# Will this change to a Trainium2 kernel pass its check?

The kernel runs 3 model parts in a row (whispe, codegen350, persimmon) on the 8 cores of one Trainium2 chip. It is written with Tile and Bass and kept as a source tree under src/, which a build step joins into one file. The check builds it, runs it in the instruction-level simulator with the race detector on, and compares the outputs with a reference. The source before the change passes.

## The change

~~~diff
--- a/src/persimmon/down.py
+++ b/src/persimmon/down.py
@@ -1,15 +1,16 @@
 from src.common.finish import send_partial
 from src.persimmon.config import FIRST_COLUMN, TILES
 BANKS = (4, 6, 0, 2)
-def run(k):
+TURNS = [(j, half) for half in range(2) for j in range(TILES)]
+def run(k, turns):
     jobs = []
-    for turn in range(2 * TILES):
-        j, half = divmod(turn, 2)
+    for turn in turns:
+        j, half = TURNS[turn]
         cols = slice(1024 * half, 1024 * (half + 1))
         pairs = [(k["p.hid"][:, m, :], k[f"p.wdn{m // 2}"][:, m % 2, cols]) for m in range(8)]
         jobs.append((BANKS[turn], pairs, j, k.take(f"p.part{turn}")))
     k.pipeline.run("p_down", [k["p.hid"], *(k[f"p.wdn{i}"] for i in range(4))], jobs)
-    for turn in range(2 * TILES):
+    for turn in turns:
         at = FIRST_COLUMN + 1024 * turn
         send_partial(k, k["e.got"][:, at : at + 1024], k[f"p.part{turn}"][:])
 
--- a/src/persimmon/finish.py
+++ b/src/persimmon/finish.py
@@ -4,13 +4,12 @@
 from src.persimmon.config import FIRST, FIRST_COLUMN, ROWS, TILES
 def load(k, group):
     row(k, "p.bdn", k.ins["persimmon_b_down"], group)
-def run(k):
-    y = k.take("p.y")
-    for half in range(2):
-        cols, pair = slice(1024 * half, 1024 * (half + 1)), k.banks.pair("p_sum", 4 + 2 * half)
-        parts = [(FIRST + i, partial(k, "e.got", FIRST_COLUMN + 2048 * i + 1024 * half, 1024)) for i in range(TILES)]
-        reduce_rows(k, pair, parts, ROWS, "p.bdn", (k["c.y"],), cols.start)
-        copy_rows(k, y[:, cols], pair, ROWS)
-        collect(k, k[f"e.p{half}"], y[ROWS, cols])
-        store(k, k[f"e.p{half}"], k.outs[2][:, cols], 0, TILES)
+def run(k, half):
+    y = k.live.get("p.y") or k.take("p.y")
+    cols, pair = slice(1024 * half, 1024 * (half + 1)), k.banks.pair("p_sum", 4 + 2 * half)
+    parts = [(FIRST + i, partial(k, "e.got", FIRST_COLUMN + 1024 * (TILES * half + i), 1024)) for i in range(TILES)]
+    reduce_rows(k, pair, parts, ROWS, "p.bdn", (k["c.y"],), cols.start)
+    copy_rows(k, y[:, cols], pair, ROWS)
+    collect(k, k[f"e.p{half}"], y[ROWS, cols])
+    store(k, k[f"e.p{half}"], k.outs[2][:, cols], 0, TILES)
 
--- a/src/schedule.py
+++ b/src/schedule.py
@@ -64,6 +64,7 @@
     w_attend.run(k)
     k.consts.selectors()
     c_rotary.tables(k)
+    p_norm.widen(k)
     w_out.prepare(k)
     fold = p_fold.Fold(k, 6)
     fold.step(4)
@@ -77,12 +78,11 @@
     w_out.measure(k, w.TRAIL)
     w_up.start(k, w.LEAD, "e.h0", 2, 2).run()
     k.take("p.scaled")
-    p_norm.widen(k)
-    fold_weights(k, range(2))
     w_out.send(k, w.TRAIL, 2, "e.h1", "w.hl1")
     w_out.keep(k, w.TRAIL)
     k.stream.run_behind(p_plan.DOWN_LOADS[:2], k["w.arrived0"])
     w_down.run(k, LEAD, (0, 2, 4, 0))
+    fold_weights(k, range(2))
     for j in LEAD:
         w_down.send(k, j)
     trail = w_up.start(k, w.TRAIL, "e.h1", 2, 4)
@@ -106,6 +106,7 @@
     for j in TRAIL:
         w_down.send(k, j, k["c.arrived"])
     w_hand.to_rank0(k, w.LEAD)
+    w_hand.to_output(k, w.LEAD, LEAD)
     lead, trail = c_up.start(k, c.LEAD, 0), c_up.start(k, c.TRAIL, 2)
     lead.step(4)
     c_qkv.turns(k, 3, lambda: lead.step(10))
@@ -138,10 +139,11 @@
     c_hand.total(k, c.TRAIL, C_TRAIL, 6)
     c_hand.store(k, c.TRAIL)
     c_hand.to_rank0(k, c.TRAIL)
-    w_hand.to_output(k, w.LEAD, LEAD, k["p.arrived"])
     w_hand.to_output(k, w.TRAIL, TRAIL, k["p.arrived"])
     c_hand.to_output(k, c.LEAD, C_LEAD, k["p.arrived"])
     c_hand.to_output(k, c.TRAIL, C_TRAIL)
-    p_down.run(k)
-    p_finish.run(k)
+    p_down.run(k, range(3))
+    p_finish.run(k, 0)
+    p_down.run(k, range(3, 4))
+    p_finish.run(k, 1)
 
~~~

## Review

The diff reorders calls in src/schedule.py: p_norm.widen, fold_weights, w_hand.to_output and a split p_down and p_finish. Around the first three of these hunks, what stands between the old and the new place of p_norm.widen and fold_weights, and which takes and waits lie there?

~~~text
$ cat -n src/schedule.py | sed -n '40,119p'
40	    group = []
41	    w_norm.load(k)
42	    for one in (w_qkv.load, w_out.load, w_hand.load, c_norm.load, c_hand.load, p_finish.load):
43	        one(k, group)
44	    k.nc.scalar.preload_act_table_set(EXP_SET)
45	    k.stream.run(w_plan.LOADS[:3])
46	    k.stream.small(k.nc.sync, group)
47	    k.stream.run(w_plan.LOADS[3:] + c_plan.LOADS)
48	    for one in (w_up.load, c_up.load, p_up.load):
49	        one(k)
50	    w_attend.prepare(k)
51	    k.take_rows("w.xl", w.MINE)
52	    k.consts.late()
53	def fold_weights(k, blocks):
54	    for fb in blocks:
55	        p_fold.weights(k, fb)
56	def nothing():
57	    pass
58	def run(k):
59	    w_norm.run(k, w_qkv.Projections(k).step)
60	    k.stream.run(p_plan.UP_LOADS)
61	    k.local_rows(k["w.xl"], k.ins["whispe_x"], w.TILES)
62	    c_rotary.load(k)
63	    p_norm.load(k)
64	    w_attend.run(k)
65	    k.consts.selectors()
66	    c_rotary.tables(k)
67	    w_out.prepare(k)
68	    fold = p_fold.Fold(k, 6)
69	    fold.step(4)
70	    w_out.project(k, w.LEAD, 2)
71	    fold.step(10)
72	    w_out.measure(k, w.LEAD)
73	    w_out.send(k, w.LEAD, 4, "e.h0", "w.hl0")
74	    w_out.keep(k, w.LEAD)
75	    w_out.project(k, w.TRAIL, 0)
76	    fold.step(10)
77	    w_out.measure(k, w.TRAIL)
78	    w_up.start(k, w.LEAD, "e.h0", 2, 2).run()
79	    k.take("p.scaled")
80	    p_norm.widen(k)
81	    fold_weights(k, range(2))
82	    w_out.send(k, w.TRAIL, 2, "e.h1", "w.hl1")
83	    w_out.keep(k, w.TRAIL)
84	    k.stream.run_behind(p_plan.DOWN_LOADS[:2], k["w.arrived0"])
85	    w_down.run(k, LEAD, (0, 2, 4, 0))
86	    for j in LEAD:
87	        w_down.send(k, j)
88	    trail = w_up.start(k, w.TRAIL, "e.h1", 2, 4)
89	    trail.step(32)
90	    fold_weights(k, range(2, 6))
91	    trail.store()
92	    k.nc.scalar.preload_act_table_set(EXP_SET)
93	    k.take_rows("w.y", w.MINE)
94	    w_hand.total(k, w.LEAD, LEAD, 0)
95	    c_norm.norm(k)
96	    w_down.run(k, TRAIL, (2, 4))
97	    c_norm.send(k, 2)
98	    fold_weights(k, range(6, 8))
99	    w_hand.store(k, w.LEAD)
100	    c_attend.prepare(k)
101	    k.take_rows("c.y", c.MINE.stop)
102	    fold.step(8)
103	    warm(k, 5, 14)
104	    c_qkv.project(k, 3)
105	    k.stream.run_behind(p_plan.DOWN_LOADS[2:], k["c.arrived"])
106	    for j in TRAIL:
107	        w_down.send(k, j, k["c.arrived"])
108	    w_hand.to_rank0(k, w.LEAD)
109	    lead, trail = c_up.start(k, c.LEAD, 0), c_up.start(k, c.TRAIL, 2)
110	    lead.step(4)
111	    c_qkv.turns(k, 3, lambda: lead.step(10))
112	    c_qkv.values(k, 5)
113	    fold.turn(5)
114	    c_attend.maxima(k, 1, lambda: lead.step(4))
115	    lead.step(32)
116	    c_attend.weights(k, 1, lambda: trail.step(6))
117	    c_attend.values(k, 1)
118	    trail.step(32)
119	    lead.store()
~~~

The lines show p_norm.widen moving from line 80, after k.take("p.scaled") and w_up.start at 78, to before w_out.prepare at 67, and fold_weights(range(2)) moving past w_out.send at 82, run_behind at 84 and w_down.run at 85. The hunks in src/persimmon/down.py and the moved p_down tiles depend on where p. tiles lie. Which tiles does src/persimmon/plan.py, named by p_plan at line 60, place, at which offsets and with whom?

~~~text
$ cat -n src/persimmon/plan.py | sed -n '1,70p'
1	from src.common.arena import Buffer
2	from src.common.stream import Load, whole
3	from src.common.types import AXES, BF16, F32
4	SHARDS = {"persimmon_w_up": (None, AXES), "persimmon_b_up": (AXES,), "persimmon_w_down": (AXES, None)}
5	WEIGHTS = [
6	    *(Buffer(f"p.wup{i}", (128, 4, 1024), BF16, "w.qkv", "p.up") for i in range(4)),
7	    *(Buffer(f"p.wdn{i}", (128, 2, 2048), BF16, ("w.up", "c.qkv")[i // 2], "p.down") for i in range(4)),
8	]
9	WORK = [
10	    Buffer("p.z", (64, 1024), BF16, "p.norm", "p.norm"),
11	    Buffer("p.zl", (128, 8, 32), BF16, "p.norm", "p.up"),
12	    Buffer("p.row", (1, 1024), F32, "c.qkv", "c.qkv"),
13	    Buffer("p.scaled", (128, 2, 1024), BF16, "w.up", "c.norm"),
14	    Buffer("p.relu", (128, 2, 256), F32, "p.up", "p.up"),
15	    Buffer("p.hid", (128, 8, 256), BF16, "p.up", "p.down"),
16	    *(Buffer(f"p.part{i}", (128, 1024), BF16, "p.down", "p.finish") for i in range(4)),
17	    Buffer("p.y", (64, 2048), BF16, "p.finish", "p.finish"),
18	]
19	def _up(i):
20	    half, first = i // 2, 4 * (i % 2)
21	    def source(ins):
22	        rows = ins["persimmon_w_up"].rearrange("(h p k) n -> h p k n", h=2, k=8)
23	        return rows[half][:, first : first + 4, :]
24	    return Load(f"p.wup{i}", whole, source)
25	def _down(i):
26	    return Load(f"p.wdn{i}", whole, lambda ins: ins["persimmon_w_down"].rearrange("(m p) n -> p m n", p=128)[:, 2 * i : 2 * i + 2, :])
27	UP_LOADS = [_up(i) for i in range(4)]
28	DOWN_LOADS = [_down(i) for i in range(4)]
~~~

Lines 9-17 give each tile a first and last phase rather than an offset: p.y and p.part{i} share p.finish, p.zl runs from p.norm to p.up. Buffer is imported from src.common.arena. How does that file place tiles, and does it tolerate p.part3 taken after p.y?

~~~text
$ cat -n src/common/arena.py | sed -n '1,70p'
1	from dataclasses import dataclass
2	from concourse import mybir
3	ALIGN = 64
4	LIMIT = 190 * 1024
5	@dataclass(frozen=True)
6	class Buffer:
7	    name: str
8	    shape: tuple
9	    dtype: object
10	    born: str
11	    dies: str
12	    @property
13	    def size(self):
14	        n = 4 if self.dtype == mybir.dt.float32 else 2
15	        for d in self.shape[1:]:
16	            n *= d
17	        return -(-n // ALIGN) * ALIGN
18	def pack(buffers, stages):
19	    at = {s: i for i, s in enumerate(stages)}
20	    placed, where = [], {}
21	    for b in buffers:
22	        lo, hi = at[b.born], at[b.dies]
23	        assert lo <= hi, f"{b.name} dies before it is born"
24	        busy = sorted((o, o + s) for o, s, l, h in placed if l <= hi and lo <= h)
25	        spot = 0
26	        for start, end in busy:
27	            if start - spot >= b.size:
28	                break
29	            spot = max(spot, end)
30	        assert spot + b.size <= LIMIT, f"{b.name}: no room at {spot} for {b.size} bytes"
31	        assert b.name not in where, f"{b.name} is listed twice"
32	        placed.append((spot, b.size, lo, hi))
33	        where[b.name] = spot
34	    return where
35	class Arena:
36	    def __init__(self, pool, buffers, stages):
37	        self.pool = pool
38	        self.buffers = {b.name: b for b in buffers}
39	        self.where = pack(buffers, stages)
40	    def take(self, name):
41	        b = self.buffers[name]
42	        return self.pool.tile(list(b.shape), b.dtype, offset=self.where[name], name=name.replace(".", "_"))
~~~

The phases of src/persimmon/plan.py lines 10-17 need an order. Where in src/ are the phase names p.norm, p.down and p.finish listed, and which tiles start or end in the phases p.down and p.finish?

~~~text
$ grep -rnE '"p\.(finish|down|norm|up)"|"p\.(y|zl?|scaled|row)"|PHASES' src
src/schedule.py:30:    "c.attend", "c.up", "c.down", "w.last", "c.hand", "p.norm", "c.late", "p.up", "p.down", "p.finish", "end",
src/schedule.py:79:    k.take("p.scaled")
src/persimmon/norm_in.py:14:    RowNorm(k, k[f"c.total{ROWS.start}"], ROWS).write(k.take("p.z"))
src/persimmon/norm_in.py:16:    own, to = k.take("p.zl"), hidden(k, "e.h1", 32)
src/persimmon/norm_in.py:17:    turn_rows(k, "p_turn", bank, own, k["p.z"], ROWS, lambda half: k.exchange.gather_blocks(to, own[:], half))
src/persimmon/plan.py:6:    *(Buffer(f"p.wup{i}", (128, 4, 1024), BF16, "w.qkv", "p.up") for i in range(4)),
src/persimmon/plan.py:7:    *(Buffer(f"p.wdn{i}", (128, 2, 2048), BF16, ("w.up", "c.qkv")[i // 2], "p.down") for i in range(4)),
src/persimmon/plan.py:10:    Buffer("p.z", (64, 1024), BF16, "p.norm", "p.norm"),
src/persimmon/plan.py:11:    Buffer("p.zl", (128, 8, 32), BF16, "p.norm", "p.up"),
src/persimmon/plan.py:12:    Buffer("p.row", (1, 1024), F32, "c.qkv", "c.qkv"),
src/persimmon/plan.py:13:    Buffer("p.scaled", (128, 2, 1024), BF16, "w.up", "c.norm"),
src/persimmon/plan.py:14:    Buffer("p.relu", (128, 2, 256), F32, "p.up", "p.up"),
src/persimmon/plan.py:15:    Buffer("p.hid", (128, 8, 256), BF16, "p.up", "p.down"),
src/persimmon/plan.py:16:    *(Buffer(f"p.part{i}", (128, 1024), BF16, "p.down", "p.finish") for i in range(4)),
src/persimmon/plan.py:17:    Buffer("p.y", (64, 2048), BF16, "p.finish", "p.finish"),
src/persimmon/fold.py:23:        k, nc, row = self.k, self.k.nc, self.k.take("p.row")
src/persimmon/fold.py:34:    one, two, part = block(k, 0, fb), block(k, 1, fb), k["p.scaled"]
src/persimmon/finish.py:8:    y = k.take("p.y")
src/codegen350/plan.py:33:    Buffer("c.y", (128, 1024), BF16, "w.late", "p.finish"),
~~~

In src/common/arena.py lines 18-34 give static offsets by stage overlap, and line 42 opens a pool tile there at take time; p.part3 and p.y overlap in stages, so they get disjoint bytes. The schedule.py lines list p.up, p.down, p.finish in that order. The grep shows widen's file as likely src/persimmon/norm_in.py. What does p_norm.widen write, on which engine, and into which tile?

~~~text
$ cat -n src/persimmon/norm_in.py | sed -n '1,40p'
1	from src.common.landing import hidden
2	from src.common.norms import RowNorm
3	from src.common.transpose import BLOCKS, turn_rows
4	from src.common.types import BF16, F32, PARTS
5	from src.persimmon.config import ROWS
6	def load(k):
7	    for x in ("g", "b"):
8	        t = k.live[f"p.{x}m"] = k.small.tile([PARTS, 2, BLOCKS], BF16, name=f"p_{x}m", bufs=1)
9	        k.nc.sync.dma_start(out=t[:], in_=k.ins[f"persimmon_{x}_m"].rearrange("(h p k) -> p h k", h=2, k=BLOCKS))
10	    k.live["p.gm32"] = k.small.tile([PARTS, 2, BLOCKS], F32, name="p_gm32", bufs=1)
11	def widen(k):
12	    k.nc.scalar.copy(out=k["p.gm32"][:], in_=k["p.gm"][:])
13	def norm(k):
14	    RowNorm(k, k[f"c.total{ROWS.start}"], ROWS).write(k.take("p.z"))
15	def send(k, bank):
16	    own, to = k.take("p.zl"), hidden(k, "e.h1", 32)
17	    turn_rows(k, "p_turn", bank, own, k["p.z"], ROWS, lambda half: k.exchange.gather_blocks(to, own[:], half))
~~~

widen at lines 11-12 copies p.gm to p.gm32 on nc.scalar, both in k.small with bufs=1, and p.gm is loaded by line 9 called at schedule.py line 63, before the new place of widen. p.gm32's readers are not shown yet. What do fold.weights and Fold.step in src/persimmon/fold.py read and write, and in which order do they hold against the moved fold_weights(range(2))?

~~~text
$ cat -n src/persimmon/fold.py | sed -n '1,60p'
1	from src.common.types import ACT, ALU, F32, PARTS
2	BLOCKS, HALVES = 8, 2
3	def block(k, half, fb):
4	    return k[f"p.wup{2 * half + fb // 4}"][:, fb % 4, :]
5	class Fold:
6	    def __init__(self, k, bank):
7	        self.k, self.row = k, k.banks.pair("p_row", bank)
8	        self.products = self._products()
9	    def _products(self):
10	        k, last = self.k, HALVES * BLOCKS - 1
11	        for i in range(last + 1):
12	            half, fb = divmod(i, BLOCKS)
13	            for n, ps in enumerate(self.row):
14	                k.nc.tensor.matmul(
15	                    ps[:1, 0, :], lhsT=k["p.bm"][:, half, fb : fb + 1], rhs=block(k, half, fb)[:, 512 * n : 512 * (n + 1)],
16	                    start=i == 0, stop=i == last,
17	                )
18	                yield
19	    def step(self, count):
20	        for _ in range(count):
21	            next(self.products, None)
22	    def turn(self, bank):
23	        k, nc, row = self.k, self.k.nc, self.k.take("p.row")
24	        for n, ps in enumerate(self.row):
25	            nc.scalar.copy(out=row[:, 512 * n : 512 * (n + 1)], in_=ps[:1, 0, :])
26	        ps = k.banks.f32("p_column", bank)
27	        for m in range(BLOCKS):
28	            nc.tensor.matmul(
29	                ps[:, 0, m : m + 1], lhsT=row[:, PARTS * m : PARTS * (m + 1)], rhs=k.consts.one[:], start=True, stop=True
30	            )
31	        k.live["p.bias"] = k.small.tile([PARTS, BLOCKS], F32, name="p_bias", bufs=1)
32	        nc.vector.tensor_tensor(out=k["p.bias"][:], in0=ps[:, 0, :BLOCKS], in1=k["p.bup"][:], op=ALU.add)
33	def weights(k, fb):
34	    one, two, part = block(k, 0, fb), block(k, 1, fb), k["p.scaled"]
35	    gains = [k["p.gm32"][:, half, fb : fb + 1] for half in range(HALVES)]
36	    k.nc.scalar.activation(out=part[:, fb % 2, :], in_=two, func=ACT.Copy, scale=gains[1])
37	    k.nc.vector.scalar_tensor_tensor(out=one, in0=one, scalar=gains[0], in1=part[:, fb % 2, :], op0=ALU.mult, op1=ALU.add)
~~~

fold.py line 37 overwrites p.wup half 0, which Fold reads in its first 16 matmuls; schedule.py lines 69, 71 and 76 give 4 + 10 + 10 = 24, so that hazard is closed, and lines 36-37 read p.gm32 after widen. By plan.py lines 7, 15, 17, p.y is born in p.finish while p.wdn and p.hid die in p.down, yet turn 3 now follows p.y. Which Buffer declarations exist in src/, to compute the offsets?

~~~text
$ grep -rnE 'Buffer\(|Arena\(|[.]take\(self|def take' src
src/main.py:15:    Buffer("k.ident", (128, 128), BF16, "start", "end"),
src/main.py:16:    Buffer("k.select", (128, 6, 96), BF16, "start", "end"),
src/main.py:17:    Buffer("k.swap", (128, 128), BF16, "start", "end"),
src/main.py:18:    Buffer("k.mask_q", (128, 128), BF16, "start", "end"),
src/main.py:19:    Buffer("k.mask_k", (128, 128), BF16, "start", "end"),
src/main.py:20:    Buffer("k.ones", (128, 512), BF16, "start", "end"),
src/main.py:21:    Buffer("k.rows", ROWS_SHAPE, BF16, "start", "end"),
src/main.py:27:        k = Kit(tc, tc.nc, ins, outs, Arena(sbuf, schedule.buffers(TABLES), schedule.STAGES), Banks(psum), small)
src/common/landing.py:4:    Buffer("e.mix", (128, 768), BF16, "start", "end"),
src/common/landing.py:5:    Buffer("e.h0", (128, 4096), BF16, "start", "end"),
src/common/landing.py:6:    Buffer("e.h1", (128, 2048), BF16, "start", "end"),
src/common/landing.py:7:    Buffer("e.got", (128, 6144), BF16, "start", "end"),
src/common/kit.py:16:    def take(self, name):
src/common/kit.py:19:    def take_rows(self, name, used):
src/common/arena.py:40:    def take(self, name):
src/whispe/plan.py:10:    Buffer("w.wq", (128, 8, 128), BF16, "start", "w.qkv"),
src/whispe/plan.py:11:    Buffer("w.wk", (128, 8, 128), BF16, "start", "w.qkv"),
src/whispe/plan.py:12:    Buffer("w.wv", (128, 8, 128), BF16, "start", "w.attend"),
src/whispe/plan.py:13:    Buffer("w.wo", (128, 8, 1024), BF16, "start", "w.out"),
src/whispe/plan.py:14:    Buffer("w.wup", (128, 8, 512), BF16, "start", "w.late"),
src/whispe/plan.py:15:    Buffer("w.wdn", (128, 4, 1024), BF16, "start", "w.late"),
src/whispe/plan.py:18:    Buffer("w.x", (128, 6, 1024), BF16, "start", "w.norm"),
src/whispe/plan.py:19:    Buffer("w.xl", (128, 1024), BF16, "start", "w.out"),
src/whispe/plan.py:20:    Buffer("w.junk", (128, 1024), BF16, "start", "w.norm"),
src/whispe/plan.py:21:    Buffer("w.h", (128, 8, 768), BF16, "w.norm", "w.attend"),
src/whispe/plan.py:22:    Buffer("w.q", (128, 2, 768), BF16, "start", "w.attend"),
src/whispe/plan.py:23:    Buffer("w.k", (128, 2, 768), BF16, "start", "w.attend"),
src/whispe/plan.py:24:    Buffer("w.v", (128, 2, 6, 128), BF16, "start", "w.attend"),
src/whispe/plan.py:25:    Buffer("w.p", (128, 2, 2, 6, 256), BF16, "w.attend", "w.attend"),
src/whispe/plan.py:26:    Buffer("w.mix", (128, 768), BF16, "w.attend", "w.out"),
src/whispe/plan.py:27:    Buffer("w.hi", (128, 1024), BF16, "w.out", "w.last"),
src/whispe/plan.py:28:    Buffer("w.lo", (128, 1024), BF16, "w.out", "w.last"),
src/whispe/plan.py:29:    Buffer("w.z", (96, 1024), BF16, "w.out", "w.out"),
src/whispe/plan.py:30:    Buffer("w.hl0", (128, 8, 64), BF16, "w.out", "w.late"),
src/whispe/plan.py:31:    Buffer("w.hl1", (128, 8, 32), BF16, "w.out", "w.late"),
src/whispe/plan.py:32:    Buffer("w.hid", (128, 4, 768), BF16, "w.up", "w.late"),
src/whispe/plan.py:33:    *(Buffer(f"w.part{j}", (128, 1024), BF16, "w.down", "w.late") for j in range(6)),
src/whispe/plan.py:34:    Buffer("w.y", (128, 1024), BF16, "w.hand", "c.late"),
src/persimmon/plan.py:6:    *(Buffer(f"p.wup{i}", (128, 4, 1024), BF16, "w.qkv", "p.up") for i in range(4)),
src/persimmon/plan.py:7:    *(Buffer(f"p.wdn{i}", (128, 2, 2048), BF16, ("w.up", "c.qkv")[i // 2], "p.down") for i in range(4)),
(70 lines in all)
~~~

The listing stopped at 40 of 70 lines, but it shows src/main.py line 27 packing schedule.buffers(TABLES) with schedule.STAGES, and e. and k. buffers that live from start to end. Offsets depend on the order of that list. In which order does src/schedule.py list the buffers, and how are the stages ordered?

~~~text
$ cat -n src/schedule.py | sed -n '18,39p'
18	from src.persimmon import plan as p_plan
19	from src.whispe import attend as w_attend
20	from src.whispe import config as w
21	from src.whispe import ffn_down as w_down
22	from src.whispe import ffn_up as w_up
23	from src.whispe import hand_over as w_hand
24	from src.whispe import norm_in as w_norm
25	from src.whispe import out_proj as w_out
26	from src.whispe import plan as w_plan
27	from src.whispe import qkv as w_qkv
28	STAGES = (
29	    "start", "w.norm", "w.qkv", "w.attend", "w.out", "w.up", "w.down", "w.hand", "c.norm", "w.late", "c.qkv", 
30	    "c.attend", "c.up", "c.down", "w.last", "c.hand", "p.norm", "c.late", "p.up", "p.down", "p.finish", "end",
31	)
32	LEAD, TRAIL = range(4), range(4, 6)
33	C_LEAD, C_TRAIL = range(2, 4), range(2)
34	def shards():
35	    return {**w_plan.SHARDS, **c_plan.SHARDS, **p_plan.SHARDS}
36	def buffers(tables):
37	    weights = [*w_plan.WEIGHTS, *c_plan.WEIGHTS, *p_plan.WEIGHTS]
38	    return [*tables, *landing.BUFFERS, *weights, *w_plan.WORK, *c_plan.WORK, *p_plan.WORK]
39	def load(k):
~~~

schedule.py lines 37-38 order the list: tables, landing, WEIGHTS of w, c, p, then WORK of w, c, p; lines 28-31 give 22 stages, with p.down before p.finish. The first-fit offset of p.y depends also on src/codegen350/plan.py, seen at c.y above. Which sizes and stages do its weights and work have, above all those live in p.up, p.down and p.finish?

~~~text
$ cat -n src/codegen350/plan.py | sed -n '1,50p'
1	from src.common.arena import Buffer
2	from src.common.stream import Load, blocked, tall, whole
3	from src.common.types import AXES, BF16
4	SHARDS = {
5	    "codegen350_w_q": (None, AXES), "codegen350_w_k": (None, AXES), "codegen350_w_v": (None, AXES),
6	    "codegen350_w_o": (AXES, None), "codegen350_w_up": (None, AXES), "codegen350_b_up": (AXES,),
7	    "codegen350_w_down": (AXES, None),
8	}
9	WEIGHTS = [
10	    Buffer("c.wq", (128, 8, 128), BF16, "start", "c.qkv"),
11	    Buffer("c.wk", (128, 8, 128), BF16, "start", "c.qkv"),
12	    Buffer("c.wv", (128, 8, 128), BF16, "start", "c.qkv"),
13	    Buffer("c.wo", (128, 1024), BF16, "start", "c.late"),
14	    Buffer("c.wup", (128, 8, 512), BF16, "start", "c.late"),
15	    Buffer("c.wdn", (128, 4, 1024), BF16, "start", "c.late"),
16	    Buffer("c.cos", (128, 512), BF16, "start", "c.qkv"),
17	    Buffer("c.sin", (128, 512), BF16, "start", "c.qkv"),
18	]
19	WORK = [
20	    Buffer("c.angle", (128, 2, 4, 16), BF16, "start", "w.attend"),
21	    Buffer("c.wide", (128, 2, 4, 128), BF16, "w.attend", "w.attend"),
22	    Buffer("c.z", (64, 1024), BF16, "c.norm", "c.norm"),
23	    Buffer("c.hl", (128, 8, 64), BF16, "c.norm", "c.attend"),
24	    Buffer("c.raw", (128, 3, 512), BF16, "c.qkv", "c.qkv"),
25	    Buffer("c.turn", (128, 4, 512), BF16, "c.qkv", "c.qkv"),
26	    Buffer("c.q", (128, 2, 512), BF16, "w.late", "c.late"),
27	    Buffer("c.k", (128, 2, 512), BF16, "w.late", "c.late"),
28	    Buffer("c.v", (128, 2, 4, 128), BF16, "w.late", "c.late"),
29	    Buffer("c.p", (128, 2, 2, 4, 256), BF16, "c.attend", "c.late"),
30	    *(Buffer(f"c.mix{i}", (128, 256), BF16, "c.attend", "c.late") for i in range(2)),
31	    *(Buffer(f"c.hid{i}", (128, 4, 256), BF16, "c.attend", "c.late") for i in range(2)),
32	    *(Buffer(f"c.part{j}", (128, 1024), BF16, "c.down", "c.late") for j in range(4)),
33	    Buffer("c.y", (128, 1024), BF16, "w.late", "p.finish"),
34	]
35	LOADS = [
36	    Load("c.wq", whole, blocked("codegen350_w_q")),
37	    Load("c.wk", whole, blocked("codegen350_w_k")),
38	    Load("c.wv", whole, blocked("codegen350_w_v")),
39	    Load("c.wup", whole, blocked("codegen350_w_up")),
40	    Load("c.wo", whole, lambda ins: ins["codegen350_w_o"][:, :]),
41	    Load("c.wdn", whole, tall("codegen350_w_down")),
42	]
~~~

With B the end of the start-to-end tiles, p.wdn0 (8192 bytes, from w.up) fits first at B+0, since w.wq, w.wk, w.wv and w.wo (2048+2048+2048+16384) are over. In p.finish no wdn or hid blocks B+0, and c.y, live beside p.wdn0 and p.wdn1, cannot lie there; p.y (4096 bytes) gets B+0 to B+4096, on p.wdn0's m=0 rows. How does the library treat an overlapping pool.tile with an offset, and later reads of the older tile?

~~~text
$ grep -rnE 'offset.*(overlap|release|pool|tile)|(overlap|stale|released|evict).*(tile|alloc|pool)|(already|after).*release' lib/concourse
(library or docs, not printed)
~~~

The grep pointed to lib/concourse/tile_autobufs.py lines 3614 and 3651, an error about live tiles that overlap and a derivation of pairs where a tile is allocated on another's bytes after its release. When a fixed-offset tile is allocated while an older one on the same bytes still has a later reader, does this code refuse, order a wait or ignore the overlap?

~~~text
$ cat -n lib/concourse/tile_autobufs.py | sed -n '3560,3639p'
(library or docs, not printed)
~~~

tile_autobufs.py lines 3592-3619 assert against a tile placed on bytes whose occupant is still live in the committed schedule, and call the needed wait a backward edge that can close a cycle. Those lines do not show whether a fixed offset reaches this assert. What do the documents say of a tile with an offset that must wait for an older tile read later in program order?

~~~text
$ grep -rnE 'offset=|[Dd]eadlock|(fixed|explicit|same|overlapping) (offset|bytes)|previous (tile|occupant)' docs
(library or docs, not printed)
~~~

docs/trainium-docs/programming-models/02-tile.md lines 48 and 206 answer: tiles placed with offset= are allowed to overlap, and Tile holds back the first write of such a tile until every tile written before it on those bytes has been used for the last time. In a tc.manual_schedule region, for an engine whose written order is kept there, the compile ends in a deadlock where one instruction requires a slot of a pool and only an instruction written later on the same engine frees it. Whether this code stands in such a region was not read. Whether copy_rows and the later p_down share an engine is open, since src/common/pipeline code was not read; likely they do.

## Verdict

1. The change moves widen, fold_weights(range(2)) and w_hand.to_output, and splits p_down and p_finish so that turn 3 follows p_finish.run(k, 0).
2. Fold: widen stays after p_norm.load (schedule.py 63). fold.py 37 overwrites half 0 of p.wup; Fold reads it in 16 matmuls and 4+10+10=24 are issued by line 76. Closed.
3. Columns: sends use 1024*turn, reads 1024*(2*half+i), equal under TURNS if TILES is 2 (likely). Closed on that condition.
4. Bytes: arena.py 18-34 shares bytes by stage. p.wdn0 (w.up to p.down) lands at B+0, B being the end of the permanent tiles, for the w weights there are over. p.y is born only in p.finish, so first fit gives it B+0 to B+4096, on p.wdn0. Before, each p_down read preceded p.y.
5. Now copy_rows writes p.y for half 0 before turn 3 reads p.wdn0. The first write of p.y must wait until p.wdn0 is released, and its last reader is turn 3, written later. If pipeline.run joins its matmuls with copies on the engine of copy_rows, that engine waits on itself. The tile list passed to pipeline.run makes a joined section likely. This weighs most: a cycle of slot waits.
6. Open: the body of pipeline.run, the engine of copy_rows, the arrival counts behind partial, and the queue order of the moved to_output without p.arrived.

Forecast: deadlock.

## The check

~~~text
tile_stack_whispe_codegen350_persimmon.py: 43 modules, 1315 lines
E   concourse.bass_interp.DeadlockException: Deadlock detected!
E   Tile p_y_1883 (needed by I-1894, InstTensorCopy from src/common/finish.py:20) is waiting for a slot of tag 'offset=33408 bytes=4096 bufs=1 align_bytes=32' of pool 'arena' (bufs=1); live tiles on the bytes of that tag's free slots: p_wdn0_994.
E   If tiles on the same bytes must be live at the same time, give one of them other bytes, for example with offset= or a larger ring window.
Core 0 deadlocked waiting for tile slot p_y_1883 (space=SB, bytes=524288, tag=Some("offset=33408 bytes=4096 bufs=1 align_bytes=32_arena_95")) in I-1894
Core 0 deadlocked waiting for tile slot p_y_1883 (space=SB, bytes=524288, tag=Some("offset=33408 bytes=4096 bufs=1 align_bytes=32_arena_95")) in I-1895
(cores stuck: [0]; every core's waits and its program are in check.log)
1 failed
~~~

## Finding the cause

The check stopped at the build: p_y_1883 at offset 33408, 4096 bytes, waits while p_wdn0_994 is live, as forecast in step 5; the engine chain is still open. The message names src/common/finish.py line 20. Where is pipeline.run defined, and does it open a joined section?

~~~text
$ grep -rnE 'tile_critical|critical\(|class Pipeline|pipeline =|def copy_rows|def send_partial|acquire=' src
src/main.py:28:        k.stream, k.pipeline = Stream(k), Pipeline(k)
src/common/stream.py:24:            with k.tc.tile_critical(name=f"load_{one.buffer}", done={(sem, 16): [tile]}):
src/common/stream.py:29:        with k.tc.tile_critical(name="small_loads", done={(sem, 16 * len(group)): tiles}):
src/common/finish.py:6:def send_partial(k, got, part, after=None):
src/common/finish.py:19:def copy_rows(k, out, pair, rows):
src/common/exchange.py:11:        self.handle.wait_inc(sem, inc, acquire=[dst])
src/common/pipeline.py:3:class Pipeline:
src/common/pipeline.py:13:        with k.tc.tile_critical(name=name, done=done):
~~~

The grep shows Pipeline in src/common/pipeline.py, with a tc.tile_critical at line 13 that k.pipeline.run likely opens. Which engines does that section take, and so why can turn 3 not go ahead of the copy from src/common/finish.py line 20?

~~~text
$ cat -n src/common/pipeline.py | sed -n '1,60p'
1	from src.common.types import PARTS
2	RING = 3
3	class Pipeline:
4	    def __init__(self, kit):
5	        self.kit, self.count = kit, 0
6	        names = ("full", "dve", "act")
7	        self.sets = [[kit.tc.alloc_semaphore(f"pipe{i}_{x}") for x in names] for i in range(RING)]
8	    def run(self, name, operands, jobs):
9	        k, nc = self.kit, self.kit.nc
10	        full, dve, act = self.sets[self.count % RING]
11	        self.count += 1
12	        done, pairs_at, last_use = {(full, 2 * len(jobs)): operands}, {}, {}
13	        with k.tc.tile_critical(name=name, done=done):
14	            for turn, (bank, pairs, j, out) in enumerate(jobs):
15	                pair = pairs_at.get(bank) or k.banks.pair(name, bank)
16	                pairs_at[bank] = pair
17	                done[(dve, turn + 1)], done[(act, turn + 1)] = [pair[0], out], [pair[1], out]
18	                for n, ps in enumerate(pair):
19	                    if bank in last_use:
20	                        nc.tensor.wait_ge((dve, act)[n], last_use[bank])
21	                    self.fill(ps[:, 0, :], pairs, j, n).then_inc(full, 1)
22	                nc.vector.wait_ge(full, 2 * turn + 1)
23	                nc.vector.tensor_copy(out=out[:, :512], in_=pair[0][:, 0, :]).then_inc(dve, 1)
24	                nc.scalar.wait_ge(full, 2 * turn + 2)
25	                nc.scalar.copy(out=out[:, 512:], in_=pair[1][:, 0, :]).then_inc(act, 1)
26	                last_use[bank] = turn + 1
27	    def fill(self, ps, pairs, j, n):
28	        for i, (left, right) in enumerate(pairs):
29	            mm = self.kit.nc.tensor.matmul(
30	                ps, lhsT=left[:, PARTS * j : PARTS * (j + 1)], rhs=right[:, 512 * n : 512 * (n + 1)],
31	                start=i == 0, stop=i == len(pairs) - 1,
32	            )
33	        return mm
~~~

In src/common/finish.py, line 20 holds the stuck InstTensorCopy. Which engine issues the copies of copy_rows?

~~~text
$ cat -n src/common/finish.py | sed -n '1,50p'
1	from src.common.banks import WIDE
2	from src.common.order import behind
3	from src.common.params import add_row
4	from src.common.types import SLICE
5	ROW = 2048
6	def send_partial(k, got, part, after=None):
7	    k.exchange.scatter(got, part, "R (S t) c -> S (R t) c", after)
8	def reduce_rows(k, pair, parts, rows, bias, residuals, at=0):
9	    nc, sel = k.nc, k.consts.select
10	    for n, ps in enumerate(pair):
11	        wide, out = slice(512 * n, 512 * (n + 1)), ps[rows, 0, :]
12	        add_row(k, out, bias, slice(at + wide.start, at + wide.stop), start=True, stop=False)
13	        for one in residuals:
14	            nc.tensor.matmul(out, lhsT=k.consts.ident[:, rows], rhs=one[:, wide], start=False, stop=False)
15	        for i, (j, got) in enumerate(parts):
16	            nc.tensor.matmul(out, lhsT=sel[:, j, rows], rhs=got[:, wide], start=False, stop=i == len(parts) - 1)
17	def collect(k, box, rows):
18	    k.exchange.gather(box[:, :, :], rows, "R p c -> S R p c")
19	def copy_rows(k, out, pair, rows):
20	    k.nc.vector.tensor_copy(out=out[rows, :WIDE], in_=pair[0][rows, 0, :])
21	    k.nc.scalar.copy(out=out[rows, WIDE:], in_=pair[1][rows, 0, :])
22	def store(k, box, out, first, tiles, after=None):
23	    view = out.rearrange("(j r t) c -> j t r c", r=8, t=SLICE)
24	    for i in range(tiles):
25	        rows = box[:, i * SLICE : (i + 1) * SLICE, :].rearrange("r t c -> t r c")
26	        dma = k.nc.sync.dma_start(out=view[first + i], in_=rows, max_dma_last_dim=ROW)
27	        if after is not None:
28	            behind(k, dma, after, "keeps the queues free for an exchange")
~~~

The check names p_y_1883 and p_wdn0_994, and every place where the scheduler stopped should be in the log. Which instructions stand blocked?

~~~text
$ grep -rnE 'p_wdn0|p_y_1883|I-189[0-9]|p_down' check.log
2:Core 0, ins I-1896, InstRemoteDMABroadcastHostgenTriggerAnt from src/common/exchange.py:8 deadlocked waiting for instruction I-1894, InstTensorCopy from src/common/finish.py:20 to complete in instruction I-1896
3:Core 0, ins I-1896, InstRemoteDMABroadcastHostgenTriggerAnt from src/common/exchange.py:8 deadlocked waiting for instruction I-1895, InstTensorCopy from src/common/finish.py:21 to complete in instruction I-1896
4:Core 0, ins I-1897, InstRemoteWaitInc from src/common/exchange.py:11 deadlocked waiting for instruction I-1896, InstRemoteDMABroadcastHostgenTriggerAnt from src/common/exchange.py:8 to complete in instruction I-1897
5:Core 0, ins I-1898, InstDMACopy from src/common/finish.py:26 deadlocked waiting for instruction I-1896, InstRemoteDMABroadcastHostgenTriggerAnt from src/common/exchange.py:8 to complete in instruction I-1898
6:Core 0, ins I-1898, InstDMACopy from src/common/finish.py:26 deadlocked waiting for instruction I-1897, InstRemoteWaitInc from src/common/exchange.py:11 to complete in instruction I-1898
7:Core 0, ins I-1899, InstDMACopy from src/common/finish.py:26 deadlocked waiting for instruction I-1896, InstRemoteDMABroadcastHostgenTriggerAnt from src/common/exchange.py:8 to complete in instruction I-1899
8:Core 0, ins I-1899, InstDMACopy from src/common/finish.py:26 deadlocked waiting for instruction I-1897, InstRemoteWaitInc from src/common/exchange.py:11 to complete in instruction I-1899
9:Core 0, ins I-1902, BassTileCriticalSection from src/common/pipeline.py:13 deadlocked waiting for instruction I-1894, InstTensorCopy from src/common/finish.py:20 to start in instruction I-1902
10:Core 0, ins I-1902, BassTileCriticalSection from src/common/pipeline.py:13 deadlocked waiting for instruction I-1895, InstTensorCopy from src/common/finish.py:21 to start in instruction I-1902
27:Core 0, ins I-1928, InstRemoteDMABroadcastHostgenTriggerAnt from src/common/exchange.py:8 deadlocked waiting for instruction I-1897, InstRemoteWaitInc from src/common/exchange.py:11 to start in instruction I-1928
54:Core 0, ins I-1947, BassTilePoolBoundary (release boundary of pool banks) from src/main.py:26 deadlocked waiting for instruction I-1895, InstTensorCopy from src/common/finish.py:21 to complete in instruction I-1947
63:Core 0, ins I-1947, BassTilePoolBoundary (release boundary of pool banks) from src/main.py:26 deadlocked waiting for instruction I-1894, InstTensorCopy from src/common/finish.py:20 to complete in instruction I-1947
69:Core 0, ins I-1949, BassTilePoolBoundary (release boundary of pool arena) from src/main.py:26 deadlocked waiting for instruction I-1895, InstTensorCopy from src/common/finish.py:21 to complete in instruction I-1949
74:Core 0, ins I-1949, BassTilePoolBoundary (release boundary of pool arena) from src/main.py:26 deadlocked waiting for instruction I-1896, InstRemoteDMABroadcastHostgenTriggerAnt from src/common/exchange.py:8 to complete in instruction I-1949
[cut]
~~~

pipeline.py lines 13-25 answer: the section holds PE, vector and scalar; finish.py lines 20-21 issue on vector and scalar. check.log lines 9-10 show section I-1902 waiting for I-1894 and I-1895 to start, and the check's output shows these waiting for the slot of p.y. Does a p.y born in p.down, apart from p.wdn and p.hid, pass?

The build stops because p_y_1883, written by I-1894 (vector) and I-1895 (scalar) at src/common/finish.py lines 20-21, needs bytes that p_wdn0_994 still holds. In src/persimmon/plan.py line 17 p.y is born in p.finish and line 7 lets p.wdn0 die in p.down, so pack in src/common/arena.py line 24 sees no overlap and puts both at the same offset. The change calls p_finish.run(k, 0) before p_down.run(k, range(3, 4)) in src/schedule.py. Turn 3 still reads p.wdn0 inside the critical section of src/common/pipeline.py line 13, I-1902, which uses PE, vector and scalar and, in check.log lines 9-10, waits for I-1894 and I-1895 to start. These wait for the release of p.wdn0, which follows I-1902: a cycle.

~~~diff
--- a/src/persimmon/plan.py
+++ b/src/persimmon/plan.py
@@ -14,7 +14,7 @@
     Buffer("p.relu", (128, 2, 256), F32, "p.up", "p.up"),
     Buffer("p.hid", (128, 8, 256), BF16, "p.up", "p.down"),
     *(Buffer(f"p.part{i}", (128, 1024), BF16, "p.down", "p.finish") for i in range(4)),
-    Buffer("p.y", (64, 2048), BF16, "p.finish", "p.finish"),
+    Buffer("p.y", (64, 2048), BF16, "p.down", "p.finish"),
 ]
 def _up(i):
     half, first = i // 2, 4 * (i % 2)
~~~

pack will keep p.y apart from p.wdn0 to p.wdn3 and p.hid, so I-1894 and I-1895 need no release by turn 3 and the slot cycle should vanish. The build likely completes and the outputs likely match; arrival counts behind partial and the moved to_output were not read and remain the risk.

~~~text
tile_stack_whispe_codegen350_persimmon.py: 43 modules, 1315 lines
Relative error of output 0 in the simulator: 3.464e-03
Relative error of output 1 in the simulator: 4.918e-03
Relative error of output 2 in the simulator: 5.756e-03
1 passed
~~~

## Why

In src/persimmon/plan.py, p.y was born in p.finish and p.wdn0 died in p.down, so pack in src/common/arena.py gave them shared bytes. The changed src/schedule.py called p_finish.run(k, 0) before turn 3 of p_down. The copies I-1894 (vector) and I-1895 (scalar) into p.y waited for a slot whose bytes p.wdn0 held, while the critical section I-1902, which reads p.wdn0, waited for these copies to start. Tile's scheduler stopped the build. With only the birth of p.y changed to p.down, the check passed, which bears out the shared bytes; no run isolates the wait for the start.

In these runs, p.y on p.wdn0's bytes failed with a p_down section after p.y's first write; it held with each p_down section before that write, or with p.y born in p.down.

Read before the verdict: src/schedule.py:40-119, src/persimmon/plan.py:1-70, src/common/arena.py:1-70, src/persimmon/norm_in.py:1-40, src/persimmon/fold.py:1-60, src/schedule.py:18-39, src/codegen350/plan.py:1-50, lib/concourse/tile_autobufs.py:3560-3639.
